# Will this change to a Trainium2 kernel pass its check?

The kernel runs 3 model parts in a row (tinystar, lstm, stablelm) on the 8 cores of one Trainium2 chip. It is written with Tile and Bass and kept as a source tree under src/, which a build step joins into one file. The check builds it, runs it in the instruction-level simulator with the race detector on, and compares the outputs with a reference. The source before the change passes.

## The change

~~~diff
--- a/src/tinystar/ffn.py
+++ b/src/tinystar/ffn.py
@@ -4,7 +4,7 @@
 from src.common.warm import warm
 from src.tinystar.config import B_M, B_UP, BLOCKS, D, EPS, G_M, KT, PARTS, UT
 from src.tinystar.project import normed
-GROUPS = ((0, 0, 4), (0, 4, 5), (0, 8, 0), (1, 0, 1), (1, 4, 4), (1, 8, 5))
+UP_BANKS = (4, 5, 0, 1, 4, 5)
 def chain(s, out, lhs, weights, part, ready, stop):
     n = 6 * len(weights)
     for k in range(n):
@@ -37,31 +37,25 @@
     norm.finish_stats(s, p, EPS)
     s.pe.wait(s.dve, s.dve.n)
     awake(3)
-def up(s, arena, p, l, weights):
-    nc, groups, counts = s.lanes.nc, [], {}
-    for g, (side, first, bank) in enumerate(GROUPS):
-        if g >= 4:
-            s.pe.wait(s.act, groups[g - 4])
-        ht = (p.ht, p.htx[l])[side]
-        for i in range(4):
-            t = first + i
-            w = weights[t // 6][:, :, t % 6::6]
+def up(s, arena, p, l, weights, side, counts):
+    nc, ht = s.lanes.nc, (p.ht, p.htx[l])[side]
+    for g, bank in enumerate(UP_BANKS[3 * side:3 * side + 3]):
+        if side and g:
+            s.pe.wait(s.act, counts[0, 4 * g - 1])
+        for t in range(4 * g, 4 * g + 4):
+            i, w = t % 4, weights[t // 6][:, :, t % 6::6]
             for k in range(KT):
                 last = nc.tensor.matmul(arena.bank(bank)[:, i * P:(i + 1) * P], lhsT=w[:, k, :], rhs=ht[:, k, :], start=k == 0, stop=k == KT - 1)
         n = s.pe.mark(last)
-        if side:
-            if first:
-                p.slots.free(s, weights[first // 4 - 1])
-            else:
-                arrived = n
+        first = n if g == 0 else first
+        if side and g:
+            p.slots.free(s, weights[g - 1])
         s.act.wait(s.pe, n)
-        for i in range(4):
-            t = first + i
-            n = s.act.mark(nc.scalar.activation(p.hid[:, side, t, :], arena.bank(bank)[:, i * P:(i + 1) * P], Act.Gelu_apprx_tanh,
-                                                bias=p.vec[l][:, B_UP + t:B_UP + t + 1]))
-            counts[side, t] = n
-        groups.append(n)
-    return counts, arrived
+        for t in range(4 * g, 4 * g + 4):
+            i = t % 4
+            counts[side, t] = s.act.mark(nc.scalar.activation(p.hid[:, side, t, :], arena.bank(bank)[:, i * P:(i + 1) * P], Act.Gelu_apprx_tanh,
+                                                              bias=p.vec[l][:, B_UP + t:B_UP + t + 1]))
+    return first
 def others(s, arena, p, weights, counts):
     for h, (cols, lane) in enumerate(zip(PARTS, (s.act, s.dve))):
         out = arena.bank(6 + h)[:, 0:cols.stop - cols.start]
@@ -92,9 +86,11 @@
     with Section(lanes, f"up{l}") as s:
         if beside:
             beside(s)
-        counts, arrived = up(s, arena, p, l, ups)
+        counts = {}
+        up(s, arena, p, l, ups, 0, counts)
+        own(s, arena, c, p, l, p.hid[:, 0], downs, D, 1, lambda k: s.pe.wait(s.act, counts[0, k]), False)
+        arrived = up(s, arena, p, l, ups, 1, counts)
         s.hand(s.act, p.hid)
-        own(s, arena, c, p, l, p.hid[:, 0], downs, D, 1, lambda k: s.pe.wait(s.act, counts[0, k]), False)
         others(s, arena, p, downs, counts)
         s.done(s.pe, p.ht, p.htx[l], *downs, p.hid, p.rows[l], c.ones, *pairs)
         s.done(s.act, p.vec[l], pairs[0], pairs[2], pairs[3])
--- a/src/tinystar/project.py
+++ b/src/tinystar/project.py
@@ -1,6 +1,7 @@
 from src.common import norm
 from src.common.order import Section
 from src.common.types import P, Act, Alu
+from src.common.warm import warm
 from src.tinystar.config import B_A, B_KV, B_Q, E, G_A, HEADS, KT, PARTS, PER, ROWS, SCALE
 def normed(s, arena, c, p, l, gain, bias):
     vec = p.vec[l]
@@ -45,7 +46,6 @@
             s.give(2 + n, lane)
             s.done(lane, arena.pairs[1 + n // 2])
         counts.append(ready)
-    p.slots.free(s, w)
     s.done(s.pe, p.ht, *arena.pairs[1:])
     s.done(s.dve, p.qt, p.vec[l])
     s.done(s.act, p.qt, p.vec[l])
@@ -57,7 +57,10 @@
         s.done(s.dve, p.mv, p.xn, *p.x)
         keys_values(s, arena, p, l, tiles)
         s.done(s.pe, p.xn, c.ident)
-        counts = queries(s, arena, p, l, p.slots.take(), tiles)
+        w = p.slots.take()
+        counts = queries(s, arena, p, l, w, tiles)
+        warm(s, arena, 1, c.ident[:], w[:, 0, 0:512], 7)
+        p.slots.free(s, w)
         c.table(s, Act.Exp)
         s.sp.wait(s.pe, counts[2])
         stream.pump(s, loads)
--- a/src/tinystar/start.py
+++ b/src/tinystar/start.py
@@ -1,6 +1,7 @@
 from src.common import moves, norm
 from src.common.order import Section
 from src.common.types import F32, P, Alu
+from src.common.warm import warm
 from src.tinystar import load
 from src.tinystar.config import E, EPS, NEG, PARTS, ROWS
 def gaps(nc, gap):
@@ -34,6 +35,9 @@
         stream.pump(s, 2)
         c.load_core(s)
         rows_beyond(s, p)
+        s.pe.wait(s.dve, s.dve.n - 2)
+        warm(s, arena, 0, c.ident[E:P, :], p.qt[E:P, 0, :], 8)
+        s.done(s.pe, p.qt)
         norm.stats(s, [p.tokens[:, part] for part in PARTS], p, EPS)
         for part, x in zip(PARTS, p.x):
             moves.copy(s, s.act, x[:], p.tokens[:, part])
~~~

## Review

The change reorders the up projection into two side passes around own() in src/tinystar/ffn.py, and adds warm() calls in project.py and start.py. Which files make up src, so that warm, Section and Slots can be located?

~~~text
$ wc -l src/*
    1 src/NAME
  206 src/build.py
   38 src/common/arena.py
   35 src/common/consts.py
   37 src/common/exchange.py
   15 src/common/moves.py
   28 src/common/norm.py
   76 src/common/order.py
   42 src/common/stream.py
    6 src/common/types.py
    7 src/common/warm.py
  129 src/duet.py
   62 src/lstm/cell.py
    6 src/lstm/config.py
   18 src/lstm/load.py
   35 src/lstm/plan.py
   41 src/lstm/project.py
   38 src/lstm/start.py
   25 src/lstm/steps.py
   10 src/main.py
   25 src/outputs.py
   51 src/schedule.py
  143 src/stablelm/attend.py
   11 src/stablelm/config.py
   88 src/stablelm/heads.py
   17 src/stablelm/keys.py
   42 src/stablelm/load.py
   16 src/stablelm/output.py
   55 src/stablelm/plan.py
  168 src/tinystar/attend.py
   16 src/tinystar/config.py
  118 src/tinystar/ffn.py
   17 src/tinystar/layers.py
   54 src/tinystar/load.py
   46 src/tinystar/plan.py
   65 src/tinystar/project.py
   61 src/tinystar/start.py
 1848 total
~~~

The listing shows src/common/warm.py at 7 lines and src/common/order.py at 76 lines, among the files of src. What does Section in src/common/order.py do for wait, mark, done and hand?

~~~text
$ cat -n src/common/order.py | sed -n '1,76p'
1	class Lane:
2	    def __init__(self, engine, sem):
3	        self.engine, self.sem, self.n, self.seen = engine, sem, 0, {}
4	    def mark(self, inst, by=1):
5	        inst.then_inc(self.sem, by)
6	        self.n += by
7	        return self.n
8	    def wait(self, other, n):
9	        if n > self.seen.get(other, 0):
10	            self.engine.wait_ge(other.sem, n)
11	            self.seen[other] = n
12	    def wait_self(self):
13	        self.wait(self, self.n)
14	class Lanes:
15	    def __init__(self, tc, dmas):
16	        nc = tc.nc
17	        self.tc, self.nc = tc, nc
18	        self.spare = [tc.alloc_semaphore(f"dma{i}") for i in range(dmas)]
19	        self.pe = Lane(nc.tensor, tc.alloc_semaphore("lane_pe"))
20	        self.act = Lane(nc.scalar, tc.alloc_semaphore("lane_act"))
21	        self.dve = Lane(nc.vector, tc.alloc_semaphore("lane_dve"))
22	        self.pool = Lane(nc.gpsimd, tc.alloc_semaphore("lane_pool"))
23	        self.sp = Lane(nc.sync, None)
24	        self.dmas = []
25	    def dma(self):
26	        lane = Lane(None, self.spare.pop(0))
27	        self.dmas.append(lane)
28	        return lane
29	class Section:
30	    def __init__(self, lanes, name):
31	        self.lanes, self.name, self.keys, self.credits, self.arrivals = lanes, name, {}, {}, {}
32	        self.ends, self.hands, self.banks = {}, [], {}
33	        self.pe, self.act, self.dve, self.pool, self.sp = lanes.pe, lanes.act, lanes.dve, lanes.pool, lanes.sp
34	    def _all(self):
35	        return [self.pe, self.act, self.dve, self.pool, self.sp, *self.lanes.dmas]
36	    def __enter__(self):
37	        for lane in self._all():
38	            lane.n, lane.seen = 0, {}
39	        self.guard = self.lanes.tc.tile_critical(name=self.name, done=self.keys)
40	        self.guard.__enter__()
41	        return self
42	    def done(self, lane, *tensors):
43	        self.banks.update({(lane, t.name): (lane.n, t) for t in tensors if t.name.startswith("banks")})
44	        self.ends.setdefault(lane, {}).update((t.name, t) for t in tensors if not t.name.startswith("banks"))
45	    def hand(self, lane, *tensors, skip=0):
46	        self.hands.append((lane, lane.n + skip, tensors))
47	    def alone(self, c, lane, *tensors):
48	        self.hand(lane, *tensors)
49	        lane.mark(lane.engine.copy(c.spark[:], c.minus_half[:]) if lane is self.act else lane.engine.engine_nop())
50	    def early(self, lane, *tensors):
51	        lane.engine.clobber_nop([lane.engine.lower_ap(t[:]) for t in tensors])
52	    def give(self, what, lane, n=None):
53	        self.credits.setdefault(what, []).append((lane, lane.n if n is None else n))
54	    def claim(self, lane, *what):
55	        for one in what:
56	            for other, n in self.credits.pop(one, ()):
57	                lane.wait(other, n)
58	    def arrived(self, lane, tensor):
59	        for dma, n in self.arrivals.get(tensor.name, ()):
60	            lane.wait(dma, n)
61	    def load(self, lane, out, in_, *tensors, engine=None, run=None):
62	        cap = {"max_dma_last_dim": run} if run else {}
63	        n = lane.mark((engine or self.lanes.nc.sync).dma_start(out=out, in_=in_, **cap), 16)
64	        if tensors:
65	            self.done(lane, *tensors)
66	        return n
67	    def __exit__(self, *args):
68	        if args[0] is None:
69	            for (lane, _), (n, bank) in self.banks.items():
70	                self.keys.setdefault((lane.sem, n), []).append(bank[:])
71	            for lane, n, tensors in self.hands:
72	                self.keys.setdefault((lane.sem, min(n, lane.n)), []).extend(t[:] for t in tensors)
73	            for lane in self._all():
74	                if lane.n:
75	                    self.keys.setdefault((lane.sem, lane.n), []).extend(t[:] for t in self.ends.get(lane, {}).values())
76	        return self.guard.__exit__(*args)
~~~

The listing shows src/common/warm.py at 7 lines, the helper behind the new calls in project.py and start.py. Which matmuls does it issue, into which bank and with what ordering?

~~~text
$ cat -n src/common/warm.py | sed -n '1,7p'
1	def warm(s, arena, bank, lhs, rhs, n):
2	    s.claim(s.pe, bank)
3	    for _ in range(n):
4	        last = s.lanes.nc.tensor.matmul(arena.bank(bank), lhsT=lhs, rhs=rhs, start=True, stop=True)
5	    if n:
6	        s.pe.mark(last)
7	        s.done(s.pe, arena.pairs[bank // 2])
~~~

The listing shows src/tinystar/start.py at 61 lines; the change adds warm matmuls there that read p.qt and c.ident. What does this file write before and after that point, and on which engine?

~~~text
$ cat -n src/tinystar/start.py | sed -n '1,61p'
1	from src.common import moves, norm
2	from src.common.order import Section
3	from src.common.types import F32, P, Alu
4	from src.tinystar import load
5	from src.tinystar.config import E, EPS, NEG, PARTS, ROWS
6	def gaps(nc, gap):
7	    for g in range(P // ROWS):
8	        nc.gpsimd.iota(gap[ROWS * g:ROWS * (g + 1), :], [[-128, 2], [-1, 8], [-8, 16]], base=0, channel_multiplier=8,
9	                       allow_small_or_imprecise_dtypes=True)
10	def rows_beyond(s, p):
11	    nc = s.lanes.nc
12	    s.dve.mark(nc.vector.memset(p.qt[E:P, :, :], 0.0))
13	    s.dve.mark(nc.vector.memset(p.kt[E:P, :, :], 1.0))
14	    s.dve.mark(nc.vector.memset(p.vt[:, :, E:], 1.0))
15	    s.done(s.dve, p.qt, p.kt, p.vt)
16	def masks(s, arena, c, p, gap):
17	    nc = s.lanes.nc
18	    s.dve.mark(nc.vector.tensor_scalar(gap[:], gap[:], c.core[:, 0:1], 0.0, Alu.add, Alu.is_ge))
19	    s.dve.wait_self()
20	    n = s.dve.mark(nc.vector.tensor_scalar(p.mask[:], gap[:], 1.0, -NEG, Alu.subtract, Alu.mult))
21	    s.pe.wait(s.dve, n)
22	    ps = arena.bank16(6)[:, 0:2 * P]
23	    n = moves.turn(s, c, ps, [p.mask[:, j * P:(j + 1) * P] for j in range(2)])
24	    moves.copy_after(s, s.act, p.maskt[:].rearrange("p j n -> p (j n)"), ps, (s.pe, n))
25	    s.done(s.dve, gap, p.mask, c.core)
26	    s.done(s.act, p.maskt, arena.pairs[3])
27	    s.done(s.pe, arena.pairs[3])
28	def run(lanes, arena, c, p, stream, ins, vectors):
29	    nc = lanes.nc
30	    gap = arena.region("act", skip=36 * 1024).take("gap", [P, 2 * P], F32)
31	    gaps(nc, gap)
32	    with Section(lanes, "start") as s:
33	        load.first_vectors(s, ins, p, 0, vectors, nc.scalar)
34	        stream.pump(s, 2)
35	        c.load_core(s)
36	        rows_beyond(s, p)
37	        norm.stats(s, [p.tokens[:, part] for part in PARTS], p, EPS)
38	        for part, x in zip(PARTS, p.x):
39	            moves.copy(s, s.act, x[:], p.tokens[:, part])
40	        s.done(s.act, p.tokens, *p.x)
41	        s.done(s.dve, p.tokens)
42	        load.first_columns(s, arena, c, p, 0, 4, vectors)
43	        s.done(s.pe, arena.pairs[2], c.ident)
44	        s.done(s.dve, arena.pairs[2])
45	    return gap
46	def later(lanes, arena, c, p, ins, gap, vectors):
47	    with Section(lanes, "masks") as s:
48	        masks(s, arena, c, p, gap)
49	        load.other_vectors(s, ins, p, 0, vectors)
50	        load.first_vectors(s, ins, p, 1, vectors)
51	        load.other_vectors(s, ins, p, 1, vectors)
52	        s.done(s.pe, p.mask, c.ident)
53	def second_vectors(lanes, arena, c, p):
54	    with Section(lanes, "vectors") as s:
55	        load.other_columns(s, p, 0)
56	        load.other_columns(s, p, 1)
57	        load.first_columns(s, arena, c, p, 1, 5, Arrived())
58	        s.done(s.pe, arena.pairs[2], c.ident)
59	        s.done(s.dve, arena.pairs[2])
60	class Arrived:
61	    n = 0
~~~

The listing shows src/tinystar/project.py at 65 lines; the change moves the slot release and adds a warm call into bank 1 there. In the old file, which engine last touches bank 1 and the weights w?

~~~text
$ cat -n src/tinystar/project.py | sed -n '1,65p'
1	from src.common import norm
2	from src.common.order import Section
3	from src.common.types import P, Act, Alu
4	from src.tinystar.config import B_A, B_KV, B_Q, E, G_A, HEADS, KT, PARTS, PER, ROWS, SCALE
5	def normed(s, arena, c, p, l, gain, bias):
6	    vec = p.vec[l]
7	    ready = max(norm.centre(s, p.xn[:, part], x[:], p) for part, x in zip(PARTS, p.x))
8	    tiles = []
9	    for h, (lane, ks) in enumerate(((s.dve, range(4)), (s.act, range(4, KT)))):
10	        ps = arena.bank16(6 + h)
11	        n = norm.turn(s, c, 6 + h, ps, [p.xn[:, k::KT] for k in ks], ready)
12	        lane.wait(s.pe, n)
13	        for i, k in enumerate(ks):
14	            out = norm.scale(s, lane, p.ht[:, k, :], ps[:, i * P:(i + 1) * P], vec[:, gain + k:gain + k + 1], vec[:, bias + k:bias + k + 1])
15	            tiles.append((lane, out))
16	    return tiles
17	def chain(s, out, weights, p, tiles):
18	    for k in range(KT):
19	        s.pe.wait(*tiles[k])
20	        last = s.lanes.nc.tensor.matmul(out, lhsT=weights(k), rhs=p.ht[:, k, :], start=k == 0, stop=k == KT - 1)
21	    return s.pe.mark(last)
22	def keys_values(s, arena, p, l, tiles):
23	    out = arena.bank(0)[:, 0:P]
24	    n = chain(s, out, lambda k: p.wkv[l][:, k, :], p, tiles)
25	    s.dve.wait(s.pe, n)
26	    s.dve.mark(s.lanes.nc.vector.tensor_scalar(p.kv[:], out, p.vec[l][:, B_KV:B_KV + 1], None, Alu.add))
27	    s.hand(s.dve, p.kv)
28	    s.done(s.dve, arena.pairs[0])
29	    s.done(s.pe, p.wkv[l], arena.pairs[0])
30	def queries(s, arena, p, l, w, tiles):
31	    nc, counts = s.lanes.nc, []
32	    for n in range(HEADS // 2):
33	        out = arena.bank(2 + n)[:, 0:P]
34	        s.claim(s.pe, 2 + n)
35	        ready = chain(s, out, lambda k: w[:, k, n * P:(n + 1) * P], p, tiles)
36	        for half, lane in enumerate((s.act, s.dve)):
37	            h, rows = 2 * n + half, slice(half * E, (half + 1) * E)
38	            dst = p.qt[0:E, h // PER, :].rearrange("p (m h i) -> p m h i", h=PER, i=ROWS)[:, :, h % PER, :]
39	            src, bias = out[rows].rearrange("p (m i) -> p m i", i=ROWS), p.vec[l][rows, B_Q + h:B_Q + h + 1]
40	            lane.wait(s.pe, ready)
41	            if half:
42	                lane.mark(nc.vector.tensor_scalar(dst, src, SCALE, bias, Alu.mult, Alu.add))
43	            else:
44	                lane.mark(nc.scalar.activation(dst, src, Act.Identity, bias=bias, scale=SCALE))
45	            s.give(2 + n, lane)
46	            s.done(lane, arena.pairs[1 + n // 2])
47	        counts.append(ready)
48	    p.slots.free(s, w)
49	    s.done(s.pe, p.ht, *arena.pairs[1:])
50	    s.done(s.dve, p.qt, p.vec[l])
51	    s.done(s.act, p.qt, p.vec[l])
52	    return counts
53	def run(lanes, arena, c, p, l, stream, loads):
54	    norm.power(lanes, c, p)
55	    with Section(lanes, f"project{l}") as s:
56	        tiles = normed(s, arena, c, p, l, G_A, B_A)
57	        s.done(s.dve, p.mv, p.xn, *p.x)
58	        keys_values(s, arena, p, l, tiles)
59	        s.done(s.pe, p.xn, c.ident)
60	        counts = queries(s, arena, p, l, p.slots.take(), tiles)
61	        c.table(s, Act.Exp)
62	        s.sp.wait(s.pe, counts[2])
63	        stream.pump(s, loads)
64	        s.done(s.dve, p.ht, p.rstd)
65	        s.done(s.act, p.ht)
~~~

The listing shows src/tinystar/ffn.py at 118 lines, the main file of the change. What do chain, own, others and the layer section do around up()?

~~~text
$ cat -n src/tinystar/ffn.py | sed -n '1,60p'
1	from src.common import moves, norm
2	from src.common.order import Section
3	from src.common.types import P, Act, Alu
4	from src.common.warm import warm
5	from src.tinystar.config import B_M, B_UP, BLOCKS, D, EPS, G_M, KT, PARTS, UT
6	from src.tinystar.project import normed
7	GROUPS = ((0, 0, 4), (0, 4, 5), (0, 8, 0), (1, 0, 1), (1, 4, 4), (1, 8, 5))
8	def chain(s, out, lhs, weights, part, ready, stop):
9	    n = 6 * len(weights)
10	    for k in range(n):
11	        ready(k)
12	        s.arrived(s.pe, weights[k // 6])
13	        last = s.lanes.nc.tensor.matmul(out, lhsT=lhs[:, k, :], rhs=weights[k // 6][:, k % 6, part], start=k == 0, stop=stop and k == n - 1)
14	    return last
15	def own(s, arena, c, p, l, lhs, weights, row, h, ready=lambda k: None, stop=True):
16	    part = PARTS[h]
17	    out, bias = arena.bank(2 + h)[:, 0:part.stop - part.start], p.rows[l][:, row + part.start:row + part.stop]
18	    chain(s, out, lhs, weights, part, ready, False)
19	    return s.pe.mark(s.lanes.nc.tensor.matmul(out, lhsT=c.ones[:, 0:P], rhs=bias, start=False, stop=stop))
20	def residual(s, arena, p, ends, y=None):
21	    nc, counts = s.lanes.nc, []
22	    for h, (part, n) in enumerate(zip(PARTS, ends)):
23	        s.dve.wait(s.pe, n)
24	        out = arena.bank(2 + h)[:, 0:part.stop - part.start]
25	        counts.append(s.dve.mark(nc.vector.tensor_tensor(p.x[h][:] if y is None else y[:, part], p.x[h][:], out, Alu.add)))
26	        if y is None:
27	            s.dve.wait_self()
28	            s.dve.mark(nc.vector.bn_stats(p.st[:, h, :], p.x[h][:]))
29	    s.done(s.dve, arena.pairs[1])
30	    s.hand(s.dve, *p.x)
31	    return counts
32	def statistics(s, arena, c, p, rhs):
33	    awake = lambda n: warm(s, arena, 0, c.ident[:], rhs, n)
34	    awake(6)
35	    s.pe.wait(s.dve, s.dve.n)
36	    awake(4)
37	    norm.finish_stats(s, p, EPS)
38	    s.pe.wait(s.dve, s.dve.n)
39	    awake(3)
40	def up(s, arena, p, l, weights):
41	    nc, groups, counts = s.lanes.nc, [], {}
42	    for g, (side, first, bank) in enumerate(GROUPS):
43	        if g >= 4:
44	            s.pe.wait(s.act, groups[g - 4])
45	        ht = (p.ht, p.htx[l])[side]
46	        for i in range(4):
47	            t = first + i
48	            w = weights[t // 6][:, :, t % 6::6]
49	            for k in range(KT):
50	                last = nc.tensor.matmul(arena.bank(bank)[:, i * P:(i + 1) * P], lhsT=w[:, k, :], rhs=ht[:, k, :], start=k == 0, stop=k == KT - 1)
51	        n = s.pe.mark(last)
52	        if side:
53	            if first:
54	                p.slots.free(s, weights[first // 4 - 1])
55	            else:
56	                arrived = n
57	        s.act.wait(s.pe, n)
58	        for i in range(4):
59	            t = first + i
60	            n = s.act.mark(nc.scalar.activation(p.hid[:, side, t, :], arena.bank(bank)[:, i * P:(i + 1) * P], Act.Gelu_apprx_tanh,
~~~

The listing shows src/tinystar/ffn.py at 118 lines, whose second half holds the section that calls up() and own(). In which order do its engines wait and release tiles?

~~~text
$ cat -n src/tinystar/ffn.py | sed -n '60,118p'
60	            n = s.act.mark(nc.scalar.activation(p.hid[:, side, t, :], arena.bank(bank)[:, i * P:(i + 1) * P], Act.Gelu_apprx_tanh,
61	                                                bias=p.vec[l][:, B_UP + t:B_UP + t + 1]))
62	            counts[side, t] = n
63	        groups.append(n)
64	    return counts, arrived
65	def others(s, arena, p, weights, counts):
66	    for h, (cols, lane) in enumerate(zip(PARTS, (s.act, s.dve))):
67	        out = arena.bank(6 + h)[:, 0:cols.stop - cols.start]
68	        n = s.pe.mark(chain(s, out, p.hid[:, 1], weights, cols, lambda k: s.pe.wait(s.act, counts[1, k]), True))
69	        moves.copy_after(s, lane, p.part[:, cols], out, (s.pe, n))
70	        s.hand(lane, p.part)
71	def run(lanes, arena, c, p, l, stream, exchange, loads, y=None, tail=None, beside=None):
72	    pairs = arena.pairs
73	    with Section(lanes, f"out{l}") as s:
74	        c.table(s, Act.Gelu_apprx_tanh)
75	        w_o = p.slots.take()
76	        residual(s, arena, p, [own(s, arena, c, p, l, p.mix, [w_o], 0, h) for h in range(2)])
77	        statistics(s, arena, c, p, w_o[:, 0, 0:512])
78	        p.slots.free(s, w_o)
79	        stream.pump(s, loads[0])
80	        s.done(s.pe, p.mix, p.rows[l], c.ones, pairs[1], c.ident)
81	    norm.power(lanes, c, p)
82	    ups, downs = ([p.slots.take() for _ in range(BLOCKS)] for _ in range(2))
83	    with Section(lanes, f"norm{l}") as s:
84	        normed(s, arena, c, p, l, G_M, B_M)
85	        warm(s, arena, 0, c.ident[:], ups[0][:, 0, 0:512], 4)
86	        for lane in (s.dve, s.act):
87	            s.alone(c, lane, p.ht)
88	        s.done(s.dve, p.mv, p.rstd, p.xn, p.vec[l], *p.x, pairs[3])
89	        s.done(s.act, p.vec[l], pairs[3], c.spark, c.minus_half)
90	        s.done(s.pe, p.xn, c.ident, pairs[3], ups[0])
91	    exchange.to_peer(p.htx[l][:], p.ht[:])
92	    with Section(lanes, f"up{l}") as s:
93	        if beside:
94	            beside(s)
95	        counts, arrived = up(s, arena, p, l, ups)
96	        s.hand(s.act, p.hid)
97	        own(s, arena, c, p, l, p.hid[:, 0], downs, D, 1, lambda k: s.pe.wait(s.act, counts[0, k]), False)
98	        others(s, arena, p, downs, counts)
99	        s.done(s.pe, p.ht, p.htx[l], *downs, p.hid, p.rows[l], c.ones, *pairs)
100	        s.done(s.act, p.vec[l], pairs[0], pairs[2], pairs[3])
101	        s.done(s.dve, pairs[3])
102	        s.sp.wait(s.pe, arrived)
103	        stream.pump(s, loads[1])
104	    exchange.to_peer(p.partx[:], p.part[:])
105	    with Section(lanes, f"down{l}") as s:
106	        own(s, arena, c, p, l, p.hid[:, 0], downs, D, 0, stop=False)
107	        warm(s, arena, 0, c.ident[:], downs[1][:, 0, 0:512], 4)
108	        ends = [s.pe.mark(lanes.nc.tensor.matmul(arena.bank(2 + h)[:, 0:part.stop - part.start], lhsT=c.ident[:], rhs=p.partx[:, part], start=False,
109	                                                 stop=True)) for h, part in enumerate(PARTS)]
110	        sums = residual(s, arena, p, ends, y)
111	        if tail:
112	            tail(s, sums)
113	        else:
114	            statistics(s, arena, c, p, downs[1][:, 0, 0:512])
115	        p.slots.free(s, *downs)
116	        s.sp.wait(s.pe, ends[0])
117	        stream.pump(s, loads[2])
118	        s.done(s.pe, p.hid, p.partx, p.rows[l], pairs[1], c.ident, c.ones)
~~~

The diff of src/tinystar/ffn.py moves own() ahead of the side 1 groups, whose first count sp waits for before the pump at line 103 of the old file; own() calls s.arrived for downs. When does src/common/stream.py load slots and set arrivals?

~~~text
$ cat -n src/common/stream.py | sed -n '1,42p'
1	RING = 10
2	class Load:
3	    def __init__(self, tensor, *copies, run=None):
4	        self.tensor, self.copies, self.names, self.run = tensor, copies, [tensor.name], run
5	    def over(self, *tensors):
6	        self.names += [t.name for t in tensors]
7	        return self
8	class Slots:
9	    def __init__(self, tensors):
10	        self.tensors, self.put, self.got = tensors, 0, 0
11	    def free(self, s, *tensors):
12	        s.hand(s.pe, *tensors)
13	        for t in tensors:
14	            s.give(t.name, s.pe)
15	    def load(self, view):
16	        self.put += 1
17	        t = self.tensors[(self.put - 1) % len(self.tensors)]
18	        return Load(t, (t[:], view), run=1536)
19	    def halves(self, low, high):
20	        load = self.load(low)
21	        half = load.tensor.shape[0] // 2
22	        return Load(load.tensor, (load.tensor[0:half], low), (load.tensor[half:], high), run=1536)
23	    def take(self):
24	        self.got += 1
25	        return self.tensors[(self.got - 1) % len(self.tensors)]
26	class Stream:
27	    def __init__(self, lanes):
28	        self.lanes = lanes
29	        self.rings = [lanes.dma() for i in range(RING)]
30	        self.loads, self.sent = [], 0
31	    def add(self, loads):
32	        self.loads += loads
33	    def pump(self, s, n=1):
34	        for load in self.loads[self.sent:self.sent + n]:
35	            lane = self.rings[self.sent % RING]
36	            s.sp.wait(lane, lane.n)
37	            s.claim(s.sp, *load.names)
38	            for out, in_ in load.copies:
39	                s.load(lane, out, in_, run=load.run)
40	            s.hand(lane, load.tensor)
41	            s.arrivals.setdefault(load.tensor.name, []).append((lane, lane.n))
42	            self.sent += 1
~~~

The lines of src/tinystar/ffn.py did not show the loads counts that run() receives. What order of pumps, loads and sections does src/schedule.py set?

~~~text
$ cat -n src/schedule.py | sed -n '1,51p'
1	from src.common.arena import Arena
2	from src.common.consts import Consts
3	from src.common.exchange import Exchange
4	from src.common.order import Lanes
5	from src.common.stream import RING, Stream
6	from src.duet import Duet
7	from src.outputs import Outputs
8	from src.lstm import load as lstm_load
9	from src.lstm import start as lstm_start
10	from src.lstm.config import STEPS
11	from src.lstm.plan import Plan as LstmPlan
12	from src.stablelm import load as stablelm_load
13	from src.stablelm.keys import Keys
14	from src.stablelm.plan import Plan as StablelmPlan
15	from src.tinystar import layers as tinystar
16	from src.tinystar import load as tinystar_load
17	from src.tinystar.plan import Plan as TinystarPlan
18	SENDS = 2 + 2 * 2 + 2 + STEPS + 1 + 1 + STEPS // 2 + 2 + 2
19	DMAS = RING + 4
20	def all_loads(ins, c, ts, ls, sl):
21	    first, second = tinystar_load.loads(ins, ts, 0), tinystar_load.loads(ins, ts, 1)
22	    keys = stablelm_load.cache(sl.raw, ins["stablelm_k_past"])
23	    values = stablelm_load.cache(sl.values, ins["stablelm_v_past"])
24	    w_q, w_k, w_v, w_o = stablelm_load.weights(ins, sl)
25	    slots = ts.slots.tensors
26	    for i, load in enumerate(values[12:]):
27	        load.over(sl.keys[i])
28	    for i, slot in ((0, 5), (2, 2), (4, 3), (6, 4)):
29	        for load in values[i:i + 2]:
30	            load.over(slots[slot])
31	    w_back, w_in, h0a, h0b, c0, *rest = lstm_load.loads(ins, c, ls)
32	    start = [c0.over(slots[6]), h0a.over(slots[0]), h0b.over(slots[1]), *rest]
33	    heads = [*(half.over(slots[0]) for half in w_q), *(half.over(slots[1]) for half in w_k)]
34	    w_v = [half.over(slots[6]) for half in w_v]
35	    return [*first, *second[:3], *keys[:9], *second[3:], *values[:2], w_back, w_in, *keys[9:], *start, *heads[:2], *w_v, *heads[2:], *values[2:12], *w_o, *values[12:]]
36	def run(tc, ins, outs):
37	    nc = tc.nc
38	    arena, lanes = Arena(nc), Lanes(tc, DMAS)
39	    ts, ls, sl = TinystarPlan(arena), LstmPlan(arena), StablelmPlan(arena)
40	    stream = Stream(lanes)
41	    def first(s, c):
42	        tinystar_load.first(s, ins, c, ts, lanes.dma())
43	    c = Consts(lanes, arena, first)
44	    outputs = Outputs(nc, outs, c.pid)
45	    stream.add(all_loads(ins, c, ts, ls, sl))
46	    keys, vectors = Keys(sl), lanes.dma()
47	    buffers = [*(t[:] for t in (*ts.kvall, *ts.htx, ts.partx, *ls.xt, *ls.state, sl.x, *sl.mixall, *sl.y2all)), *outputs.buffers()]
48	    with Exchange(tc, SENDS, buffers) as exchange:
49	        hand_over = lambda s, ready: lstm_start.turned(s, arena, c, ls, ready)
50	        tinystar.run(lanes, arena, c, ts, stream, exchange, ins, vectors, ls.y0, hand_over, lambda s: keys.turn(s, 14))
51	        Duet(lanes, arena, c, ls, sl, keys, stream, exchange, ins, vectors).run(outputs)
~~~

src/schedule.py lines 49-50 showed keys.turn with 14 passed to tinystar.run, likely ending up as beside. Which of its arguments does src/tinystar/layers.py hand to ffn.run, and with which loads?

~~~text
$ cat -n src/tinystar/layers.py | sed -n '1,17p'
1	from src.tinystar import attend, ffn, project, start
2	from src.tinystar.config import E, LAYERS
3	def run(lanes, arena, c, p, stream, exchange, ins, vectors, y, tail, beside):
4	    gap = start.run(lanes, arena, c, p, stream, ins, vectors)
5	    for l in range(LAYERS):
6	        project.run(lanes, arena, c, p, l, stream, (1, 0)[l])
7	        exchange.gather(p.kvall[l][:], p.kv[:])
8	        if l == 0:
9	            start.later(lanes, arena, c, p, ins, gap, vectors)
10	        attend.run(lanes, arena, c, p, l, stream, (7, 10)[l])
11	        if l == 0:
12	            start.second_vectors(lanes, arena, c, p)
13	            lanes.nc.gpsimd.memset(p.qt[E:E + 1, :, :], 0.0)
14	        if l == 0:
15	            ffn.run(lanes, arena, c, p, l, stream, exchange, (5, 4, 2))
16	        else:
17	            ffn.run(lanes, arena, c, p, l, stream, exchange, (3, 10, 0), y, tail, beside)
~~~

src/common/stream.py lines 33-42 showed pump loading in list order, and arrivals noted per section. In which order does src/tinystar/load.py list the loads of slots, and how does first_columns use pe and dve?

~~~text
$ cat -n src/tinystar/load.py | sed -n '1,54p'
1	import concourse.bass as bass
2	from src.common.stream import Load
3	from src.common.types import P, Alu
4	from src.tinystar.config import B_A, B_KV, B_M, B_Q, B_UP, BLOCKS, D, E, G_A, G_M, HEADS, KT, SCALE
5	def first(s, ins, c, p, lane):
6	    view = ins["tinystar_x"].rearrange("(i c) d -> i c d", c=8)[:, bass.ds(c.pid, 1), :]
7	    return s.load(lane, p.tokens[:], view.rearrange("i c d -> i (c d)"), p.tokens)
8	def key_value_weights(ins, p, l):
9	    view = lambda name: ins[name][l, :, :].rearrange("(p k) n -> p k n", k=KT)
10	    return Load(p.wkv[l], (p.wkv[l][:, :, 0:E], view("tinystar_w_k")), (p.wkv[l][:, :, E:P], view("tinystar_w_v")))
11	def first_vectors(s, ins, p, l, lane, engine=None):
12	    load = lambda out, in_: s.load(lane, out, in_, engine=engine)
13	    for at, name in ((G_A, "g_a"), (B_A, "b_a")):
14	        load(p.vec16[l][:, at:at + KT], ins["tinystar_" + name][l, :].rearrange("(p k) -> p k", k=KT))
15	    heads = ins["tinystar_b_q"][l, :].rearrange("(h e) -> h e", e=E)
16	    for h, name in enumerate(("b_k", "b_v")):
17	        cols = slice(h * E, (h + 1) * E)
18	        load(p.vrows[l][0:HEADS, cols], heads)
19	        load(p.vrows[l][HEADS:HEADS + 1, cols], ins["tinystar_" + name][l:l + 1, :])
20	    s.done(lane, p.vrows[l], p.vec16[l])
21	def other_vectors(s, ins, p, l, lane):
22	    load = lambda out, in_: s.load(lane, out, in_)
23	    for at, name in ((G_M, "g_m"), (B_M, "b_m")):
24	        load(p.other16[l][:, at - G_M:at - G_M + KT], ins["tinystar_" + name][l, :].rearrange("(p k) -> p k", k=KT))
25	    up = ins["tinystar_b_up"][l, :].rearrange("(b p k) -> p b k", p=P, k=KT)
26	    load(p.other16[l][:, B_UP - G_M:].rearrange("p (b k) -> p b k", k=KT), up)
27	    for h, name in enumerate(("b_o", "b_down")):
28	        load(p.rows[l][0:1, h * D:(h + 1) * D], ins["tinystar_" + name][l:l + 1, :])
29	    s.done(lane, p.rows[l], p.other16[l])
30	def first_columns(s, arena, c, p, l, bank, lane):
31	    nc = s.lanes.nc
32	    n = HEADS + 1
33	    ps = arena.bank16(bank)[:, 0:n]
34	    s.pe.wait(lane, lane.n)
35	    k = s.pe.mark(nc.tensor.transpose(ps, p.vrows[l][:], c.ident[0:n, 0:n]))
36	    s.done(s.pe, p.vrows[l])
37	    s.dve.wait(lane, lane.n)
38	    s.dve.mark(nc.vector.tensor_copy(p.vec[l][:, 0:G_M], p.vec16[l][:]))
39	    s.dve.wait(s.pe, k)
40	    s.dve.mark(nc.vector.tensor_scalar(p.vec[l][:, B_Q:B_KV], ps[:, 0:HEADS], SCALE, None, Alu.mult))
41	    s.dve.mark(nc.vector.tensor_copy(p.vec[l][:, B_KV:B_KV + 1], ps[:, HEADS:n]))
42	    s.done(s.dve, p.vec[l], p.vec16[l])
43	def other_columns(s, p, l):
44	    s.dve.mark(s.lanes.nc.vector.tensor_copy(p.vec[l][:, G_M:B_Q], p.other16[l][:]))
45	    s.done(s.dve, p.vec[l], p.other16[l])
46	def blocks(ins, p, l):
47	    view = lambda name: ins[name][l, :, :].rearrange("(p k) n -> p k n", k=KT)
48	    up = view("tinystar_w_up")
49	    down = ins["tinystar_w_down"][l, :, :].rearrange("(b p k) n -> b p k n", p=P, k=KT)
50	    w_o = ins["tinystar_w_o"][l, :, :].rearrange("(u k e) n -> u e k n", u=2, e=E)
51	    loads = [p.slots.load(view("tinystar_w_q")), p.slots.halves(w_o[0], w_o[1])]
52	    return loads + [p.slots.load(up[:, :, b * D:(b + 1) * D]) for b in range(BLOCKS)] + [p.slots.load(down[b]) for b in range(BLOCKS)]
53	def loads(ins, p, l):
54	    return [key_value_weights(ins, p, l), *blocks(ins, p, l)]
~~~

Lines read so far did not show the values of E, D, PARTS or BLOCKS. Which values does src/tinystar/config.py give them?

~~~text
$ cat -n src/tinystar/config.py | sed -n '1,16p'
1	LAYERS = 2
2	TOKENS, D, HEADS, E, FFN = 1024, 768, 12, 64, 3072
3	KT = D // 128
4	UT = FFN // 2 // 128
5	BLOCKS = UT // KT
6	EPS = 1e-5
7	SCALE = 0.125
8	NEG = -1e30
9	JT = 8
10	PARTS = (slice(0, 512), slice(512, D))
11	GROUPS, PER = 3, 4
12	ROWS = 32
13	G_A, B_A, G_M, B_M, B_UP, B_Q, B_KV = 0, 6, 12, 18, 24, 36, 48
14	VECTORS = 49
15	def upper(h):
16	    return h // 6, h % 6
~~~

The pump order of load.py is seen, and config.py closed its question: E is 64. Does the check agree that the waits, counts and banks hold?

## Verdict

1. The change runs own() between the two sides of up() and adds warm matmuls in the start and project sections.
2. Banks: side 0 uses 4, 5, 0 and side 1 uses 1, 4, 5, as GROUPS did (ffn.py line 7). Before reuse of 4 and 5, pe waits for counts[0, 3] and counts[0, 7], the same act counts as lines 43-44. own() with h=1 writes bank 3 (line 17), outside those banks; its open sum is finished in the down section.
3. Deadlock weighs most: sp waits for arrived, which now follows own(). The pumps (layers.py lines 6-17, load.py lines 50-54, in the order of schedule.py line 35) place both downs loads in the attend pumps of 7 and 10, before that wait.
4. start: rows_beyond marks three memsets, qt first, so dve.n - 2 is 1 and covers qt[E:P]. The warm matmul reads those rows alone; done(pe, qt) orders later writes. The read qt[E:P] starts at 64, and its legality stays slightly open; the next transpose uses bank 4.
5. project: warm writes bank 1 while dve may read bank 0; done lists pairs[0] at the new count. w is freed after warm, so hand covers its read. counts[2] is unaffected.
6. up() frees weights at their last reads. The kernel likely passes.

Forecast: passes.

## The check

~~~text
tile_stack_tinystar_lstm_stablelm.py: 35 modules, 1681 lines
Relative error of output 0 in the simulator: 4.581e-03
Relative error of output 1 in the simulator: 4.905e-03
Relative error of output 2 in the simulator: 5.984e-03
1 passed
~~~

## What the pass rests on

The check passed, with relative errors of at most 5.984e-03, so it agrees with the forecast. In src/tinystar/start.py the new warm matmuls read qt[E:P] in the section whose dve memset writes it. Does the check fail when their one wait for that memset is taken away?

In src/tinystar/start.py, s.pe.wait(s.dve, s.dve.n - 2) makes pe wait for count 1, the memset of qt[E:P] in rows_beyond. The warm matmuls then read qt[E:P, 0]. Tile adds no wait between instructions of one section body, and the wait for c.ident from the consts section covers an earlier dve instruction. Without the line, nothing orders the matmul reads behind the memset, so the race detector should name ts_qt, or the read should find its bytes unwritten.

~~~diff
--- a/src/tinystar/start.py
+++ b/src/tinystar/start.py
@@ -35,7 +35,6 @@
         stream.pump(s, 2)
         c.load_core(s)
         rows_beyond(s, p)
-        s.pe.wait(s.dve, s.dve.n - 2)
         warm(s, arena, 0, c.ident[E:P, :], p.qt[E:P, 0, :], 8)
         s.done(s.pe, p.qt)
         norm.stats(s, [p.tokens[:, part] for part in PARTS], p, EPS)
~~~

The build succeeds and the run fails in the start section at the warm matmuls: likely a RaceCondition on ts_qt between the dve memset and the pe read, otherwise a read of uninitialized bytes of ts_qt.

~~~text
tile_stack_tinystar_lstm_stablelm.py: 35 modules, 1680 lines
E   concourse.bass_interp.WorkerFailure: Worker process crashed during simulation: 2 (exit code 1), 3 (exit code 1), 4 (exit code 1), 5 (exit code 1), 6 (exit code 1), 7 (exit code 1), 8 (exit code 1)
E   Worker 2 raised RuntimeError: Attempt to read data for sbuf tensor timed_kernel/ts_qt_102 (id: 15) accessed memory that's uninitialized [len(self.mem_ids) = 185]
E   caused by RuntimeError: in instruction I-321: OpDebugInfo(OpDebugInfoData { op_name: None, tensorizer_id: None, filename: Some("tile_stack_tinystar_lstm_stablelm.py"), lineno: Some(247), bass_funcname: Some("common_warm__warm"), kernel_name: Some("test_tile_stack_tinystar_lstm_stablelm:timed_kernel"), 
E   (The other workers' errors are in this exception's `raised`, and on stderr.)
1 failed
~~~

## Why

In src/tinystar/start.py, rows_beyond marks three dve memsets, the one of qt[E:P] first, so s.pe.wait(s.dve, s.dve.n - 2) makes pe wait for dve count 1 before the new warm matmuls read qt[E:P, 0, :]. With that wait the check passed; with only that line removed, worker 2 stopped in common_warm__warm on an uninitialized read of ts_qt. The runs isolate this one wait: they do not isolate the new order of up() and own() in ffn.py, nor the warm call and the later p.slots.free in project.py.

In these runs, warm's read of qt[E:P, 0, :] in the start section held with a pe wait for the dve memset and failed without it, while the source before the change passed with no such read in that section.

Read before the verdict: src/common/order.py:1-76, src/common/warm.py:1-7, src/tinystar/start.py:1-61, src/tinystar/project.py:1-65, src/tinystar/ffn.py:1-60, src/tinystar/ffn.py:60-118, src/common/stream.py:1-42, src/schedule.py:1-51, src/tinystar/layers.py:1-17, src/tinystar/load.py:1-54, src/tinystar/config.py:1-16.
